# Will this change to a Trainium2 kernel pass its check?

The kernel runs 3 model parts in a row (tinyllama, hgrn, minicpm2) on the 8 cores of one Trainium2 chip. It is written with Tile and Bass and kept as a source tree under src/, which a build step joins into one file. The check builds it, runs it in the instruction-level simulator with the race detector on, and compares the outputs with a reference. The source before the change passes.

## The change

~~~diff
--- a/src/common/arena.py
+++ b/src/common/arena.py
@@ -1,12 +1,12 @@
 from src.common.types import BF16, F32, U8
 AREAS = {
     "const": 7168,
-    "ring": 112640,
+    "ring": 111360,
     "early": 20480,
-    "flow": 9216,
+    "flow": 10496,
     "mix": 12288,
     "entry": 12416,
-    "parts": 12416,
+    "parts": 12288,
     "tail": 7424,
     "work": 18432,
 }
--- a/src/common/consts.py
+++ b/src/common/consts.py
@@ -18,7 +18,7 @@
     def identity(self):
         cx, nc = self.cx, self.cx.nc
         here = self.load(self.eye32, np.eye(128))
-        cx.dve.tick(nc.vector.memset(self.minus_half[:], -0.5))
+        self.half_ready = cx.dve.tick(nc.vector.memset(self.minus_half[:], -0.5))
         cx.hold(nc.vector, here)
         self.ready = cx.dve.tick(nc.vector.tensor_copy(self.eye[:], self.eye32[:]))
     def masks(self):
--- a/src/common/exchange.py
+++ b/src/common/exchange.py
@@ -1,5 +1,5 @@
 from src.common.order import Mark
-from src.common.types import I32
+from src.common.types import F32, I32
 class Exchange:
     ARRIVALS = 16
     def __init__(self, cx):
@@ -16,8 +16,12 @@
         end = Mark(done, pool.remote_dma_broadcast_local_sem_inc)
         self.sent.append((name, end))
         return Mark(arrived, self.ARRIVALS)
+    def open(self):
+        cx, t = self.cx, self.cx.consts.minus_half
+        every = cx.arena.tile("const", "hello", [128, 8, 1], F32)
+        self.opened = self.gather("hello", every[:], t[:], cx.consts.half_ready)
     def ends(self, *kinds):
         return [end for name, end in self.sent if name.startswith(kinds)]
     def finish(self):
-        self.cx.hold(self.cx.nc.gpsimd, *self.ends(""))
+        self.cx.hold(self.cx.nc.gpsimd, self.opened, *self.ends(""))
 
--- a/src/common/stream.py
+++ b/src/common/stream.py
@@ -8,6 +8,9 @@
         for x in self.shape[1:]:
             n *= x
         return -(-n // 32) * 32
+class Gate:
+    def __init__(self, mark):
+        self.mark = mark
 class Stream:
     SEMS = 14
     def __init__(self, cx, loads):
@@ -29,8 +32,11 @@
             head = hi
     def advance(self):
         cx, nc = self.cx, self.cx.nc
-        while self.queue and (callable(self.queue[0]) or all(y.freed for y in self.queue[0].after)):
+        while self.queue and self._may_go(self.queue[0]):
             x = self.queue.pop(0)
+            if isinstance(x, Gate):
+                cx.hold(nc.sync, x.mark())
+                continue
             if callable(x):
                 x()
                 continue
@@ -48,7 +54,10 @@
                 nc.sync.dma_start(out=part(x.tile), in_=source).then_inc(self.sems[k], 16)
                 self.counts[k] += 16
             x.mark = Mark(self.sems[k], self.counts[k])
+    def _may_go(self, x):
+        return x.mark() is not None if isinstance(x, Gate) else callable(x) or all(y.freed for y in x.after)
     def get(self, name):
+        self.advance()
         x = self.loads[name]
         assert x.mark is not None, f"{name} has not been sent for"
         return x.tile, x.mark
--- a/src/hgrn/ffn_out.py
+++ b/src/hgrn/ffn_out.py
@@ -12,10 +12,6 @@
     cx.hold(nc.vector, m, s.x1[i])
     s.y1[i] = cx.dve.tick(nc.vector.tensor_tensor(p.y1[i][:], bank.f[:, 0:OWN], p.x1[:, i, :], ALU.add))
     cx.arena.wide.give(bank, s.y1[i])
-def send_rows(cx, s):
-    p = s.p
-    for i in range(3):
-        s.y0all[i] = cx.exchange.gather(f"y0r{i}", p.y0all[i][:], p.y0[i][:], s.y0[i])
-    for i in range(3):
-        s.y1all[i] = cx.exchange.gather(f"y1r{i}", p.y1all[i][:], p.y1[i][:], s.y1[i])
+def send_rows(cx, s, i):
+    s.y1all[i] = cx.exchange.gather(f"y1r{i}", s.p.y1all[i][:], s.p.y1[i][:], s.y1[i])
 
--- a/src/hgrn/plan.py
+++ b/src/hgrn/plan.py
@@ -6,11 +6,11 @@
     p.b_f, p.b_o = tile("const", "b_f2", [128, 2], F32), tile("const", "b_o2", [128, 192])
     p.cols = tile("const", "cols2", [128, 16], F32)
     p.y0T = [tile("entry", f"y0T{i}", [128, 8, 258], at=4128 * i) for i in three]
-    p.mixed = [tile("mix", f"mixed2_{i}", [128, 8, 192], at=4096 * i) for i in three]
-    p.x1all = [tile("parts", f"x1all2_{i}", [128, 8, 258], at=4128 * i) for i in three]
-    p.parts = [tile("mix", f"parts2_{i}", [128, 8, 192], at=4096 * i) for i in three]
-    p.y0all = [tile("entry", f"y0all{i}", [128, 8, 256], at=4128 * i) for i in three]
-    p.y1all = [tile("parts", f"y1all{i}", [128, 8, 192], at=4128 * i) for i in three]
+    p.y0all = [tile("mix", f"y0all{i}", [128, 8, 256], at=4096 * i) for i in three]
+    p.mixed = [tile("parts", f"mixed2_{i}", [128, 8, 192], at=4096 * i) for i in three]
+    p.x1all = [tile("entry", f"x1all2_{i}", [128, 8, 258], at=4128 * i) for i in three]
+    p.parts = [tile("parts", f"parts2_{i}", [128, 8, 192], at=4096 * i) for i in three]
+    p.y1all = [tile("entry", f"y1all{i}", [128, 8, 192], at=4128 * i) for i in three]
     p.gate = tile("work", "gate_a", [128, 3, 128], F32, at=8192), tile("work", "gate_b", [64, 3, 128], F32, at=9728)
     p.soft = tile("work", "soft_a", [128, 3, 128], F32, at=11264), tile("work", "soft_b", [64, 3, 128], F32, at=12800)
     p.hid = [tile("work", f"hid2_{i}", [128, 512], at=14336 + 1024 * i) for i in three]
--- a/src/hgrn/weights.py
+++ b/src/hgrn/weights.py
@@ -18,7 +18,7 @@
     return [r for n in ("g_a", "b_u", "b_f", "g_m") for r in own_rows("h_" + n, ins[n])]
 def bias(cx, p):
     sem = cx.tc.alloc_semaphore("b_o2_in")
-    cx.nc.sync.dma_start(out=p.b_o[:], in_=cx.inputs("hgrn")["b_o"][:].partition_broadcast(128)).then_inc(sem, 16)
+    cx.nc.gpsimd.dma_start(out=p.b_o[:], in_=cx.inputs("hgrn")["b_o"][:].partition_broadcast(128)).then_inc(sem, 16)
     p.b_o_in = Mark(sem, 16)
 def forget_bias(cx, s):
     cx.hold(cx.nc.vector, s.vectors.ready)
--- a/src/minicpm2/weights.py
+++ b/src/minicpm2/weights.py
@@ -24,7 +24,7 @@
     nc, ins = cx.nc, cx.inputs("minicpm2")
     sem = cx.tc.alloc_semaphore("minicpm2_rotary")
     for j, n in enumerate(("cos", "sin")):
-        nc.sync.dma_start(out=p.cs[:, j, :], in_=ins[n].rearrange("o e -> (o e)").partition_broadcast(N)).then_inc(sem, 16)
+        nc.scalar.dma_start(out=p.cs[:, j, :], in_=ins[n].rearrange("o e -> (o e)").partition_broadcast(N)).then_inc(sem, 16)
     p.cs_in = Mark(sem, 32)
 def shape_rotary(cx, p):
     dve = cx.nc.vector
--- a/src/schedule.py
+++ b/src/schedule.py
@@ -3,7 +3,7 @@
 from src.common.consts import Consts
 from src.common.context import Context
 from src.common.order import run, step, weave
-from src.common.stream import Stream
+from src.common.stream import Gate, Stream
 from src.common.vectors import Vectors
 from src.hgrn import ffn_in as h_in, ffn_out as h_out, gates as h_gates, output as h_output, plan as h_plan, weights as h_weights
 from src.minicpm2 import cache as m_cache, entry as m_entry, ffn as m_ffn, output as m_output, plan as m_plan, project as m_project, scores as m_scores, values as m_values, weights as m_weights
@@ -22,44 +22,57 @@
     t, h, m = SimpleNamespace(), SimpleNamespace(), SimpleNamespace()
     ti, hi, mi = cx.inputs("tinyllama"), cx.inputs("hgrn"), cx.inputs("minicpm2")
     cx.consts = Consts(cx)
-    late = t_weights.late_rows(cx, ti) + h_weights.late_rows(hi) + m_weights.late_rows(mi)
-    vectors = Vectors(cx, "late", late, cx.nc.sync)
+    vectors = Vectors(cx, "late", h_weights.late_rows(hi) + m_weights.late_rows(mi), cx.nc.scalar)
+    t.own = Vectors(cx, "own_g", t_weights.own_rows(cx, ti), cx.nc.gpsimd)
     t.gains = Vectors(cx, "gains", [(f"t_g_a{k}", ()) for k in range(16)], cx.nc.scalar, ti["g_a"].rearrange("(g n) -> g n", g=4), step=4)
     t.vectors = h.vectors = m.vectors = vectors
-    small = [lambda: t_weights.rotary(cx, t.p), vectors.load, lambda: h_weights.bias(cx, h.p), lambda: m_weights.rotary(cx, m.p)]
-    loads = t_weights.loads(cx, ti)
-    cx.stream = Stream(cx, loads[:6] + small + loads[6:] + h_weights.loads(hi) + m_weights.loads(mi))
+    gate = lambda d, i: Gate(lambda: d.get(i))
+    tl, hl, ml = t_weights.loads(cx, ti), h_weights.loads(hi), m_weights.loads(mi)
+    t.x1all, t.y0T, h.mixed, h.x1all, h.parts = {}, {}, {}, {}, {}
+    rotary = lambda: t_weights.rotary(cx, t.p)
+    cx.stream = Stream(cx, [*tl[:6], rotary, *tl[6:10], gate(t.x1all, 1), tl[10], *hl[:3], gate(t.y0T, 2), hl[3], gate(h.mixed, 0), hl[4], gate(h.mixed, 2), *ml[:3], gate(h.x1all, 2), *ml[3:]])
     t.p = t_plan.plan(cx)
     h.p = h_plan.plan(cx, t.p)
     m.p = m_plan.plan(cx, h.p)
-    for s, names in ((t, "r hT projected turned v qkT p_read pT_read attended mixT mixed x1 x1_turned x1all hid parts down y0T y0"), (h, "s mixed x1 x1_turned x1all hid parts y1 y0all y1all")):
+    for s, names in ((t, "r hT projected turned v qkT p_read pT_read attended mixT mixed x1 x1_turned hid parts down y0 y0all"), (h, "s x1 x1_turned hid y1 y1all")):
         for n in names.split():
             setattr(s, n, {})
     t.glu_done, t.next = None, h.p
-    h.y0T, h.y0, h.trailed, h.done, h.gate_free = t.y0T, t.y0, [None, None], [None, None], [None, None]
+    h.y0all, h.y0T, h.y0, h.trailed, h.done, h.gate_free = t.y0all, t.y0T, t.y0, [None, None], [None, None], [None, None]
     return t, h, m
 def body(cx, t, h, m):
     three = range(3)
     t.vectors.clear()
+    t.own.clear()
     cx.stream.advance()
     cx.consts.identity()
     t.gains.load()
     cx.consts.masks()
+    t.vectors.load()
+    m_weights.rotary(cx, m.p)
+    cx.exchange.open()
     t.gains.turn()
     for i in three:
         t_entry.entry(cx, t, i)
     t_weights.shape_rotary(cx, t.p)
     projects, attends, outputs, x1s, ins, outs, y0s = ([f(cx, t, i) for i in three] for f in (t_project.project, t_attend.attend, t_output.output, t_output.finish, t_in.ffn_in, t_out.ffn_out, t_out.finish))
+    t.own.load()
+    t_weights.own_columns(cx, t.p)
+    h_weights.bias(cx, h.p)
     step(*projects[:2])
     run(projects[0])
     step(projects[2])
     run(projects[1])
+    weave(attends[0], projects[2])
+    step(attends[1], attends[1])
+    run(outputs[0], attends[1])
     t.vectors.turn()
-    weave(attends[0], projects[2])
-    weave(outputs[0], attends[1])
-    weave(outputs[1], attends[2])
+    t.own.turn()
+    step(attends[2], attends[2])
+    run(outputs[1])
     step(x1s[0])
-    weave(outputs[2], x1s[0])
+    weave(attends[2], x1s[0])
+    run(outputs[2])
     step(x1s[1])
     t_in.join_columns(cx, t)
     weave(ins[0], x1s[1])
@@ -83,8 +96,8 @@
     weave(gates[1], y0s[2])
     h.msg_free = cx.exchange.ends("y0")
     h.flow_free = [t.y0[2]]
-    weave(h_output.output(cx, h, 0, 0, *part), m_cache.turn_keys(cx, m))
-    weave(h_output.output(cx, h, 1, 1, *part))
+    run(h_output.output(cx, h, 0, 0, *part))
+    run(h_output.output(cx, h, 1, 1, *part))
     run(gates[2])
     step(x1s[0])
     weave(h_output.output(cx, h, 2, 0, *cx.exchange.ends("s0")), x1s[0])
@@ -103,9 +116,11 @@
     m.early_free = [h.x1[2]]
     m_entry.entry(cx, m)
     m_project.clear_queries(cx, m)
-    h_out.finish(cx, h, 0)
-    h_out.finish(cx, h, 1)
-    h_out.send_rows(cx, h)
+    run(m_cache.turn_keys(cx, m))
+    for i in three[:2]:
+        h_out.finish(cx, h, i)
+    for i in three:
+        h_out.send_rows(cx, h, i)
     m_project.project(cx, m)
     m_scores.scores(cx, m)
     m_values.values(cx, m)
--- a/src/tinyllama/ffn_out.py
+++ b/src/tinyllama/ffn_out.py
@@ -23,4 +23,5 @@
     out = turn_out(cx, y, 256, p.y0m[i], s.vectors.col("h_g_a", 2), end, s.vectors.ready)
     stat = squares(cx, p.junk[:, 0:NEXT], y[:, 0:NEXT], p.y0m[i][:].bitcast(F32)[:, 128:129], end)
     s.y0T[i] = cx.exchange.gather(f"y0t{i}", s.next.y0T[i][:], p.y0m[i][:], out, stat)
+    s.y0all[i] = cx.exchange.gather(f"y0r{i}", s.next.y0all[i][:], y[:])
 
--- a/src/tinyllama/output.py
+++ b/src/tinyllama/output.py
@@ -12,17 +12,14 @@
         cx.stream.free("wo", cx.pe.now())
 def finish(cx, s, i):
     nc, p = cx.nc, s.p
-    xown, here = cx.stream.get("xown")
     bank, m = add_parts(cx, p.mixed[i], slice(0, T), s.mixed[i])
-    cx.hold(nc.vector, m, here, s.x1_turned.get(i - 2))
+    cx.hold(nc.vector, m, p.xown_in, s.x1_turned.get(i - 2))
     xb = p.xb[i % 2]
-    b = cx.dve.tick(nc.vector.tensor_tensor(xb[:], bank.f[:, 0:256], xown[:, i, :], ALU.add))
-    s.x1[i] = cx.dve.tick(nc.vector.tensor_tensor(p.x1[:, i, :], bank.f[:, 0:256], xown[:, i, :], ALU.add))
+    b = cx.dve.tick(nc.vector.tensor_tensor(xb[:], bank.f[:, 0:256], p.xown[:, i, :], ALU.add))
+    s.x1[i] = cx.dve.tick(nc.vector.tensor_tensor(p.x1[:, i, :], bank.f[:, 0:256], p.xown[:, i, :], ALU.add))
     cx.arena.wide.give(bank, s.x1[i])
-    if i == 2:
-        cx.stream.free("xown", s.x1[i])
     yield
-    end = turn_out(cx, xb, 256, p.x1m[i], s.vectors.col("t_g_m", 2), b, s.vectors.ready)
+    end = turn_out(cx, xb, 256, p.x1m[i], s.own.col("t_g_m", 2), b, s.own.ready)
     s.x1_turned[i] = cx.pe.now()
     stat = squares(cx, p.junk[:], p.x1[:, i, :], p.x1m[i][:].bitcast(F32)[:, 128:129], s.x1[i])
     s.x1all[i] = cx.exchange.gather(f"x1{i}", p.x1all[i][:], p.x1m[i][:], end, stat)
--- a/src/tinyllama/plan.py
+++ b/src/tinyllama/plan.py
@@ -23,9 +23,10 @@
     p.x1m = [tile("flow", f"x1m{i}", [128, 258]) for i in three]
     p.y0 = [tile("flow", f"y0_{i}", [128, 256]) for i in three]
     p.xb = [tile("flow", f"xb{i}", [128, 256]) for i in range(2)]
+    p.xown = tile("flow", "xown", [128, 3, 256])
     p.mixed = [tile("mix", f"mixed{i}", [128, 8, 256]) for i in three]
     p.x1all = [tile("entry", f"x1all{i}", [128, 8, 258]) for i in three]
-    p.parts = [tile("parts", f"parts{i}", [128, 8, 256], at=4128 * i) for i in three]
+    p.parts = [tile("parts", f"parts{i}", [128, 8, 256]) for i in three]
     p.wide_junk = tile("entry", "wide_junk", [128, 2048], at=0)
     p.stage = [tile("work", f"stage{i}", [128, 8, 256]) for i in range(2)]
     p.p = [tile("work", f"p{h}", [128, 384]) for h in range(4)]
--- a/src/tinyllama/weights.py
+++ b/src/tinyllama/weights.py
@@ -8,7 +8,6 @@
     x = [Load(f"x{i}", [128, D], [(lambda t: t[:], ins["x"][T * i : T * i + T, :])]) for i in range(TILES)]
     view = lambda n: ins[n].rearrange("(g p j) n -> p g (j n)", p=128, j=STEP)
     qkv = [Load(n, [128, 16, w], [(lambda t: t[:].rearrange("p (g j) n -> p g (j n)", j=STEP), view(n))]) for n, w in (("w_q", QUERY), ("w_k", KEYS), ("w_v", KEYS))]
-    rows = ins["x"].rearrange("(i p) n -> p i n", p=T)
     gu = [Load(n, [128, 16, FF], _rows_of_x1(ins[n])) for n in ("w_gate", "w_up")]
     down = ins["w_down"][0 : 128 * WHOLE, :].rearrange("(k p) n -> p k n", p=128)
     return [
@@ -17,15 +16,9 @@
         x[1],
         x[2],
         Load("wo", [128, 2, D], plain(ins["w_o"])),
-        Load("xown", [128, TILES, OWN], _own_columns(cx, rows)),
         *gu,
         Load("gu_half", [128, 16, 2 * HALF], []),
         Load("wd", [128, WHOLE + 1, D], [(lambda t: t[:, 0:WHOLE, :], down), (lambda t: t[0:HALF, WHOLE, :], ins["w_down"][128 * WHOLE : FF, :])]),
-    ]
-def _own_columns(cx, v):
-    return [
-        (lambda t: t[:, :, 0:NEXT], lambda e: v[:, :, bass.ds(cx.pid(e) * NEXT, NEXT)]),
-        (lambda t: t[:, :, NEXT:OWN], lambda e: v[:, :, bass.ds(cx.pid(e) * REST + NEXT_D, REST)]),
     ]
 def _rows_of_x1(w):
     first, rest = w[0:NEXT_D, :].rearrange("(c r) n -> r c n", r=NEXT), w[NEXT_D:D, :].rearrange("(c r) n -> r c n", r=REST)
@@ -35,12 +28,18 @@
         (lambda t: cut(t)[0:64, :, 1], first[128:NEXT]),
         (lambda t: cut(t)[64:128, :, 1], rest),
     ]
-def late_rows(cx, ins):
+def own_rows(cx, ins):
     g = ins["g_m"]
     return [
         ("t_g_m", [(slice(0, 128), lambda e: g[bass.ds(cx.pid(e) * NEXT, 128)])]),
         ("t_g_m+", [(slice(0, 64), lambda e: g[bass.ds(cx.pid(e) * NEXT + 128, 64)]), (slice(64, 128), lambda e: g[bass.ds(cx.pid(e) * REST + NEXT_D, 64)])]),
     ]
+def own_columns(cx, p):
+    pool, sem = cx.nc.gpsimd, cx.tc.alloc_semaphore("xown_in")
+    x, pid = cx.inputs("tinyllama")["x"].rearrange("(i p) n -> p i n", p=T), cx.pid(cx.nc.gpsimd)
+    pool.dma_start(out=p.xown[:, :, 0:NEXT], in_=x[:, :, bass.ds(pid * NEXT, NEXT)]).then_inc(sem, 16)
+    pool.dma_start(out=p.xown[:, :, NEXT:OWN], in_=x[:, :, bass.ds(pid * REST + NEXT_D, REST)]).then_inc(sem, 16)
+    p.xown_in = Mark(sem, 32)
 def rotary(cx, p):
     ins, sem = cx.inputs("tinyllama"), cx.tc.alloc_semaphore("tinyllama_rotary")
     for j, n in enumerate(("cos", "sin")):
~~~

## Review

The memory placement must be known, since the change moves 1280 bytes from ring to flow and makes parts 128 bytes smaller. How does src/common/arena.py turn an area and an offset into an address?

~~~text
$ cat -n src/common/arena.py | sed -n '1,50p'
1	from src.common.types import BF16, F32, U8
2	AREAS = {
3	    "const": 7168,
4	    "ring": 112640,
5	    "early": 20480,
6	    "flow": 9216,
7	    "mix": 12288,
8	    "entry": 12416,
9	    "parts": 12416,
10	    "tail": 7424,
11	    "work": 18432,
12	}
13	class Bank:
14	    def __init__(self, tensor):
15	        self.tensor, self.f, self.h = tensor, tensor[:], tensor[:].bitcast(BF16)
16	class Ring:
17	    def __init__(self, banks):
18	        self.left = [(b, ()) for b in banks]
19	    def take(self):
20	        return self.left.pop(0)
21	    def give(self, bank, *marks):
22	        self.left.append((bank, marks))
23	class Arena:
24	    def __init__(self, nc, stack):
25	        self.nc, self.placed = nc, []
26	        pad = -nc.sbuf_base % 32
27	        base = nc.sbuf_base + pad
28	        self.slab = stack.enter_context(nc.sbuf_tensor("arena", [128, pad + sum(AREAS.values())], U8))
29	        self.start, self.end, self.used = {}, {}, {}
30	        for name, size in AREAS.items():
31	            self.start[name], self.end[name], self.used[name] = base, base + size, base
32	            base += size
33	        self.banks = [Bank(stack.enter_context(nc.psum_tensor(f"bank{i}", [128, 512], F32))) for i in range(8)]
34	        self.small, self.wide = Ring(self.banks[0:2]), Ring(self.banks[2:8])
35	    def tile(self, area, name, shape, dtype=BF16, at=None):
36	        size = (4 if dtype == F32 else 2) * _product(shape[1:])
37	        offset = self.used[area] if at is None else self.start[area] + at
38	        assert offset + size <= self.end[area], f"{name}: {size} bytes at {offset - self.start[area]} of area {area}"
39	        if at is None:
40	            self.used[area] = -(-(offset + size) // 32) * 32
41	        t = self.nc.alloc_sbuf_tensor_at(name, list(shape), dtype, offset=offset)
42	        self.placed.append(t)
43	        return t
44	    def reuse(self, area, at=0):
45	        self.used[area] = self.start[area] + at
46	def _product(xs):
47	    n = 1
48	    for x in xs:
49	        n *= x
50	    return n
~~~

The arena packs its areas in sequence. How does src/common/stream.py place loads in the ring, and which queue issues them?

~~~text
$ cat -n src/common/stream.py | sed -n '1,57p'
1	from src.common.order import Mark
2	class Load:
3	    def __init__(self, name, shape, pieces):
4	        self.name, self.shape, self.pieces = name, shape, pieces
5	        self.after, self.freed, self.mark, self.tile = [], None, None, None
6	    def bytes(self):
7	        n = 2
8	        for x in self.shape[1:]:
9	            n *= x
10	        return -(-n // 32) * 32
11	class Stream:
12	    SEMS = 14
13	    def __init__(self, cx, loads):
14	        self.cx, self.queue = cx, list(loads)
15	        loads = [x for x in loads if isinstance(x, Load)]
16	        self.loads = {x.name: x for x in loads}
17	        self.sems = [cx.tc.alloc_semaphore(f"stream{k}") for k in range(self.SEMS)]
18	        self.counts, self.sent = [0] * self.SEMS, 0
19	        size = cx.arena.end["ring"] - cx.arena.start["ring"]
20	        head, live = 0, []
21	        for x in loads:
22	            if head + x.bytes() > size:
23	                head = 0
24	            lo, hi = head, head + x.bytes()
25	            x.after = [y for a, b, y in live if a < hi and lo < b]
26	            left = [(a, min(b, lo), y) for a, b, y in live if a < lo] + [(max(a, hi), b, y) for a, b, y in live if b > hi]
27	            live = left + [(lo, hi, x)]
28	            x.tile = cx.arena.tile("ring", x.name, x.shape, at=lo)
29	            head = hi
30	    def advance(self):
31	        cx, nc = self.cx, self.cx.nc
32	        while self.queue and (callable(self.queue[0]) or all(y.freed for y in self.queue[0].after)):
33	            x = self.queue.pop(0)
34	            if callable(x):
35	                x()
36	                continue
37	            if not x.pieces:
38	                x.mark = [m for y in x.after for m in y.freed]
39	                continue
40	            k = self.sent % self.SEMS
41	            self.sent += 1
42	            if self.counts[k]:
43	                cx.hold(nc.sync, Mark(self.sems[k], self.counts[k]))
44	            for y in x.after:
45	                cx.hold(nc.sync, *y.freed)
46	            for part, source in x.pieces:
47	                source = source(nc.sync) if callable(source) else source
48	                nc.sync.dma_start(out=part(x.tile), in_=source).then_inc(self.sems[k], 16)
49	                self.counts[k] += 16
50	            x.mark = Mark(self.sems[k], self.counts[k])
51	    def get(self, name):
52	        x = self.loads[name]
53	        assert x.mark is not None, f"{name} has not been sent for"
54	        return x.tile, x.mark
55	    def free(self, name, *marks):
56	        self.loads[name].freed = marks
57	        self.advance()
~~~

How does src/common/exchange.py send a gather, and which marks does it hold?

~~~text
$ cat -n src/common/exchange.py | sed -n '1,22p'
1	from src.common.order import Mark
2	from src.common.types import I32
3	class Exchange:
4	    ARRIVALS = 16
5	    def __init__(self, cx):
6	        self.cx, self.sent = cx, []
7	    def gather(self, name, every, mine, *after):
8	        return self._send(name, every, mine, after, repeat="R p f -> S p R f")
9	    def scatter(self, name, every, mine, *after):
10	        return self._send(name, every, mine, after, rearrange="R p (S f) -> S p R f")
11	    def _send(self, name, every, mine, after, **pattern):
12	        cx, pool = self.cx, self.cx.nc.gpsimd
13	        arrived, done = (cx.tc.alloc_semaphore(f"{name}_{end}") for end in ("in", "out"))
14	        cx.hold(pool, *after)
15	        pool.remote_dma_broadcast_einops(every.bitcast(I32), mine.bitcast(I32), remote_sem=arrived, local_sem=done, **pattern)
16	        end = Mark(done, pool.remote_dma_broadcast_local_sem_inc)
17	        self.sent.append((name, end))
18	        return Mark(arrived, self.ARRIVALS)
19	    def ends(self, *kinds):
20	        return [end for name, end in self.sent if name.startswith(kinds)]
21	    def finish(self):
22	        self.cx.hold(self.cx.nc.gpsimd, *self.ends(""))
~~~

The change adds tile xown to area flow and moves the parts tiles. Which tiles lie in flow, mix, entry and parts by src/tinyllama/plan.py?

~~~text
$ cat -n src/tinyllama/plan.py | sed -n '1,33p'
1	from types import SimpleNamespace
2	from src.common.types import F32
3	def plan(cx):
4	    tile, three = cx.arena.tile, range(3)
5	    p = SimpleNamespace()
6	    p.cs = tile("const", "cs", [128, 3, 2, 32])
7	    p.cos, p.sin = tile("const", "cosf", [128, 3, 64], F32), tile("const", "sinf", [128, 3, 64], F32)
8	    p.cols = tile("const", "cols", [128, 32], F32)
9	    p.junk = tile("early", "junk", [128, 256], F32)
10	    p.hT = [tile("early", f"hT{i}", [128, 16, 128]) for i in three]
11	    p.qkT = tile("early", "qkT", [128, 3, 384])
12	    p.v = tile("early", "v", [128, 3, 64])
13	    p.first, p.second = (tile("early", n, [128, 5, 64], F32) for n in ("first", "second"))
14	    p.rot = [tile("early", f"rot{i}", [128, 6, 64]) for i in range(2)]
15	    cx.arena.reuse("early", 1024)
16	    p.glu = [tile("early", f"glu{i}", [128, 512], F32) for i in three]
17	    p.row = [tile("early", f"row{i}", [128, 128], F32) for i in three]
18	    cx.arena.reuse("early", 13312)
19	    p.hid = [tile("early", f"hid{i}", [128, 768]) for i in three]
20	    p.y0m = [tile("early", f"y0m{i}", [128, 258]) for i in three]
21	    p.mixT = [tile("flow", f"mixT{i}", [128, 256]) for i in three]
22	    p.x1 = tile("flow", "x1", [128, 3, 256], F32)
23	    p.x1m = [tile("flow", f"x1m{i}", [128, 258]) for i in three]
24	    p.y0 = [tile("flow", f"y0_{i}", [128, 256]) for i in three]
25	    p.xb = [tile("flow", f"xb{i}", [128, 256]) for i in range(2)]
26	    p.mixed = [tile("mix", f"mixed{i}", [128, 8, 256]) for i in three]
27	    p.x1all = [tile("entry", f"x1all{i}", [128, 8, 258]) for i in three]
28	    p.parts = [tile("parts", f"parts{i}", [128, 8, 256], at=4128 * i) for i in three]
29	    p.wide_junk = tile("entry", "wide_junk", [128, 2048], at=0)
30	    p.stage = [tile("work", f"stage{i}", [128, 8, 256]) for i in range(2)]
31	    p.p = [tile("work", f"p{h}", [128, 384]) for h in range(4)]
32	    p.pT = [tile("work", f"pT{h}", [128, 384]) for h in range(4)]
33	    return p
~~~

The change swaps the second model's tiles between areas mix, entry and parts. Which other tiles and offsets does src/hgrn/plan.py place in those areas?

~~~text
$ cat -n src/hgrn/plan.py | sed -n '1,28p'
1	from types import SimpleNamespace
2	from src.common.types import F32
3	def plan(cx, before):
4	    tile, three, arena = cx.arena.tile, range(3), cx.arena
5	    p = SimpleNamespace(junk=before.junk, glu=before.glu, row=before.row, y0=before.y0)
6	    p.b_f, p.b_o = tile("const", "b_f2", [128, 2], F32), tile("const", "b_o2", [128, 192])
7	    p.cols = tile("const", "cols2", [128, 16], F32)
8	    p.y0T = [tile("entry", f"y0T{i}", [128, 8, 258], at=4128 * i) for i in three]
9	    p.mixed = [tile("mix", f"mixed2_{i}", [128, 8, 192], at=4096 * i) for i in three]
10	    p.x1all = [tile("parts", f"x1all2_{i}", [128, 8, 258], at=4128 * i) for i in three]
11	    p.parts = [tile("mix", f"parts2_{i}", [128, 8, 192], at=4096 * i) for i in three]
12	    p.y0all = [tile("entry", f"y0all{i}", [128, 8, 256], at=4128 * i) for i in three]
13	    p.y1all = [tile("parts", f"y1all{i}", [128, 8, 192], at=4128 * i) for i in three]
14	    p.gate = tile("work", "gate_a", [128, 3, 128], F32, at=8192), tile("work", "gate_b", [64, 3, 128], F32, at=9728)
15	    p.soft = tile("work", "soft_a", [128, 3, 128], F32, at=11264), tile("work", "soft_b", [64, 3, 128], F32, at=12800)
16	    p.hid = [tile("work", f"hid2_{i}", [128, 512], at=14336 + 1024 * i) for i in three]
17	    p.stage = [tile("work", f"stage2_{i}", [128, 8, 192], at=3072 * i) for i in range(2)]
18	    arena.reuse("early", 13312)
19	    p.trail = [tile("early", f"trail{i}", [128, 2, 128], F32) for i in range(2)]
20	    p.sm = [tile("early", f"sm{i}", [128, 256]) for i in three]
21	    p.xb = [tile("early", f"xb2_{i}", [128, 192]) for i in range(2)]
22	    arena.reuse("early", 17920)
23	    p.x1m = [tile("early", f"x1m2_{i}", [128, 258]) for i in three]
24	    arena.reuse("flow")
25	    p.x1 = tile("flow", "x1_2", [128, 3, 192], F32)
26	    p.res = tile("flow", "res2", [128, 3, 192], F32)
27	    p.y1 = [tile("flow", f"y1_{i}", [128, 192]) for i in three]
28	    return p
~~~

The plans put y0all over t.mixed in mix, h.mixed over t.parts in parts, h.x1all over y0T in entry; flow ends at 10336 of 10496 bytes. Which tiles does src/tinyllama/output.py write before a send?

~~~text
$ cat -n src/tinyllama/output.py | sed -n '1,28p'
1	from src.common.norm import squares
2	from src.common.pipes import turn_out
3	from src.common.reduce import add_parts, groups_of, send_partial
4	from src.common.types import ALU, F32
5	from src.tinyllama.config import NEXT, REST, T
6	def output(cx, s, i):
7	    p = s.p
8	    w, here = cx.stream.get("wo")
9	    lhs = [p.mixT[i][:, 128 * k : 128 * k + 128] for k in range(2)]
10	    s.mixed[i] = yield from send_partial(cx, f"mix{i}", p.stage[i % 2], p.mixed[i], groups_of(NEXT, REST), lhs, [w[:, k, :] for k in range(2)], here, s.mixT[i], *cx.exchange.ends(f"mix{i - 2}"))
11	    if i == 2:
12	        cx.stream.free("wo", cx.pe.now())
13	def finish(cx, s, i):
14	    nc, p = cx.nc, s.p
15	    xown, here = cx.stream.get("xown")
16	    bank, m = add_parts(cx, p.mixed[i], slice(0, T), s.mixed[i])
17	    cx.hold(nc.vector, m, here, s.x1_turned.get(i - 2))
18	    xb = p.xb[i % 2]
19	    b = cx.dve.tick(nc.vector.tensor_tensor(xb[:], bank.f[:, 0:256], xown[:, i, :], ALU.add))
20	    s.x1[i] = cx.dve.tick(nc.vector.tensor_tensor(p.x1[:, i, :], bank.f[:, 0:256], xown[:, i, :], ALU.add))
21	    cx.arena.wide.give(bank, s.x1[i])
22	    if i == 2:
23	        cx.stream.free("xown", s.x1[i])
24	    yield
25	    end = turn_out(cx, xb, 256, p.x1m[i], s.vectors.col("t_g_m", 2), b, s.vectors.ready)
26	    s.x1_turned[i] = cx.pe.now()
27	    stat = squares(cx, p.junk[:], p.x1[:, i, :], p.x1m[i][:].bitcast(F32)[:, 128:129], s.x1[i])
28	    s.x1all[i] = cx.exchange.gather(f"x1{i}", p.x1all[i][:], p.x1m[i][:], end, stat)
~~~

The finish stage of src/tinyllama/output.py and of ffn_out.py both send with gather. For y0, which lines of src/tinyllama/ffn_out.py write it, which marks does the y0t send hold, and when are t.parts read by add_parts?

~~~text
$ cat -n src/tinyllama/ffn_out.py | sed -n '1,25p'
1	from src.common.norm import squares
2	from src.common.pipes import turn_out
3	from src.common.reduce import add_parts, groups_of, send_partial
4	from src.common.types import ALU, F32
5	from src.tinyllama.config import HALF, NEXT, REST, T, WHOLE
6	def ffn_out(cx, s, i):
7	    p = s.p
8	    w, here = cx.stream.get("wd")
9	    hid = [p.hid[i][:, T * k : T * k + T] for k in range(WHOLE)] + [p.hid[i][0:HALF, T * WHOLE : T * WHOLE + T]]
10	    rows = [w[:, k, :] for k in range(WHOLE)] + [w[0:HALF, WHOLE, :]]
11	    s.parts[i] = yield from send_partial(cx, f"part{i}", p.stage[i % 2], p.parts[i], groups_of(NEXT, REST), hid, rows, here, s.hid[i], *cx.exchange.ends(f"part{i - 2}", "mix"))
12	    s.down[i] = cx.pe.now()
13	    if i == 2:
14	        cx.stream.free("wd", s.down[i])
15	def finish(cx, s, i):
16	    nc, p = cx.nc, s.p
17	    bank, m = add_parts(cx, p.parts[i], slice(0, T), s.parts[i])
18	    y = p.y0[i]
19	    cx.hold(nc.vector, m, s.x1[i])
20	    s.y0[i] = end = cx.dve.tick(nc.vector.tensor_tensor(y[:], bank.f[:, 0:256], p.x1[:, i, :], ALU.add))
21	    cx.arena.wide.give(bank, end)
22	    yield
23	    out = turn_out(cx, y, 256, p.y0m[i], s.vectors.col("h_g_a", 2), end, s.vectors.ready)
24	    stat = squares(cx, p.junk[:, 0:NEXT], y[:, 0:NEXT], p.y0m[i][:].bitcast(F32)[:, 128:129], end)
25	    s.y0T[i] = cx.exchange.gather(f"y0t{i}", s.next.y0T[i][:], p.y0m[i][:], out, stat)
~~~

The h.x1all tiles now arrive in area entry over y0T. Which instructions of src/hgrn/gates.py read y0T, and with which marks?

~~~text
$ cat -n src/hgrn/gates.py | sed -n '1,67p'
1	from src.common.norm import gathered_root, row
2	from src.common.pipes import chain
3	from src.common.types import ACT, ALU
4	from src.common.rows import join_halves
5	from src.hgrn.config import D, HALF, OWN, T, operand
6	def join_columns(cx, s):
7	    w, here = cx.stream.get("yuf")
8	    half, room = cx.stream.get("yu_half")
9	    for j in range(2):
10	        cx.hold_pool(here, *room)
11	        s.half = cx.pool.tick(cx.nc.gpsimd.tensor_copy(half[:, :, HALF * j : HALF * j + HALF], w[:, :, OWN * j + 128 : OWN * j + OWN]))
12	def gates(cx, s, i):
13	    nc, p = cx.nc, s.p
14	    w, here = cx.stream.get("yuf")
15	    half, _ = cx.stream.get("yu_half")
16	    x, arrived = p.y0T[i], s.y0T[i]
17	    cols = p.cols[:, 3 * (i % 2) : 3 * (i % 2) + 3]
18	    joined = join_halves(cx, x[:], T, T, arrived)
19	    r = gathered_root(cx, cols, x[:], 8, D, 128, arrived)
20	    (a, free_a), (b, free_b) = cx.arena.wide.take(), cx.arena.wide.take()
21	    tiles = operand(x)
22	    marks = []
23	    for j in range(5):
24	        out = a.f[:, T * j : T * j + T] if j < 3 else b.f[0 : (128, HALF)[j - 3], T * (j - 3) : T * (j - 2)]
25	        c = OWN * j if j < 3 else 2 * OWN + 128
26	        block = (lambda k: half[:, k, :]) if j == 3 else (lambda k: w[:, k, c : c + (128 if j < 3 else HALF)])
27	        inst = chain(cx, out, [(block(k), tiles[k]) for k in range(12)], {0: [s.half if j == 3 else here, arrived, *(free_a if j < 3 else free_b)], 8: [joined]})
28	        marks.append(cx.pe.tick(inst))
29	        if j == 1:
30	            line = row(cx, p.row[i][:], cols[:, 2:3], r)
31	        if j == 2:
32	            _recur(cx, s, i, 0, a.f[:, 0:384].rearrange("p (j t) -> p j t", t=T), None, line, marks[2])
33	            cx.arena.wide.give(a, s.gated)
34	        if j < 4:
35	            yield
36	    if i == 2:
37	        cx.stream.free("yuf", marks[4])
38	        cx.stream.free("yu_half", marks[4])
39	    f = b.f
40	    _recur(cx, s, i, 1, f[0:64, 0:T], (f[64:128, 0:T], f[0:64, T : 2 * T]), line, marks[4])
41	    cx.arena.wide.give(b, s.gated)
42	    s.s[i] = s.done[0], s.done[1]
43	def _recur(cx, s, i, h, y, uf, line, mark):
44	    nc, p, rows = cx.nc, s.p, (128, 64)[h]
45	    gate, soft, tick = p.gate[h], p.soft[h], cx.dve.tick
46	    r = p.row[i][:]
47	    cx.hold(nc.vector, mark, line, s.gate_free[h])
48	    if uf is None:
49	        m = tick(nc.vector.tensor_tensor(gate[:], y, r.unsqueeze(1).to_broadcast([128, 3, T]), ALU.mult))
50	    else:
51	        tick(nc.vector.tensor_tensor(gate[:, 0, :], y, r[0:64], ALU.mult))
52	        tick(nc.vector.tensor_tensor(gate[:, 1, :], uf[0], r[64:128], ALU.mult))
53	        m = tick(nc.vector.tensor_tensor(gate[:, 2, :], uf[1], r[0:64], ALU.mult))
54	    s.gated = m
55	    cx.hold(nc.scalar, m, s.b_f)
56	    th = cx.act.tick(nc.scalar.activation(soft[:, 0, :], gate[:, 2, :], ACT.Tanh, bias=p.b_f[0:rows, h : h + 1], scale=0.5))
57	    side = cx.act.tick(nc.scalar.activation(gate[:, 0, :], gate[:, 0, :], ACT.Silu))
58	    cx.hold(nc.vector, th)
59	    keep = tick(nc.vector.tensor_scalar(soft[:, 1, :], soft[:, 0, :], 0.5, 0.5, ALU.mult, ALU.add))
60	    lose = tick(nc.vector.tensor_scalar(soft[:, 2, :], soft[:, 0, :], -0.5, 0.5, ALU.mult, ALU.add))
61	    cx.hold(nc.vector, lose)
62	    feed = tick(nc.vector.scalar_tensor_tensor(gate[:, 1, :], gate[:, 1, :], s.vectors.col("h_b_u", 2)[0:rows, h : h + 1], soft[:, 2, :], ALU.add, ALU.mult))
63	    trail, last = p.trail[i % 2][0:rows, h, :], p.trail[(i - 1) % 2][0:rows, h, T - 1 : T]
64	    cx.hold(nc.vector, feed, s.trailed[h], *(s.trail_free if i == 0 else ()))
65	    s.trailed[h] = tick(nc.vector.tensor_tensor_scan(trail, soft[:, 1, :], gate[:, 1, :], last if i else 0.0, ALU.mult, ALU.add))
66	    cx.hold(nc.vector, s.trailed[h], side)
67	    s.done[h] = s.gate_free[h] = tick(nc.vector.tensor_tensor(p.sm[i][0:rows, T * h : T * h + T], trail, gate[:, 0, :], ALU.mult))
~~~

The h.mixed scatter now lands over t.parts in area parts, and the gates on h.mixed in the stream need its marks. What does src/hgrn/output.py send, when does it set s.mixed and s.x1all, and what must come first?

~~~text
$ cat -n src/hgrn/output.py | sed -n '1,32p'
1	from src.common.norm import squares
2	from src.common.pipes import turn_out
3	from src.common.reduce import add_parts, groups_of, send_partial
4	from src.common.types import ALU, F32
5	from src.hgrn.config import HALF, OWN, T
6	def output(cx, s, i, slot, *free):
7	    p = s.p
8	    w, here = cx.stream.get("wo2")
9	    lhs = [p.sm[i][:, 0:T], p.sm[i][0:HALF, T : 2 * T]]
10	    s.mixed[i] = yield from send_partial(cx, f"s{i}", p.stage[slot], p.mixed[i], groups_of(OWN), lhs, [w[:, 0, :], w[0:HALF, 1, :]], here, *s.s[i], *free)
11	    if i == 2:
12	        cx.stream.free("wo2", cx.pe.now())
13	def finish(cx, s, i):
14	    nc, p = cx.nc, s.p
15	    cx.hold_pool(s.y0[i], p.b_o_in, *s.flow_free)
16	    res = cx.pool.tick(nc.gpsimd.tensor_tensor(p.res[:, i, :], p.y0[i][:, 0:OWN], p.b_o[:], ALU.add))
17	    if i == 0:
18	        for t in range(3):
19	            cx.hold_pool(*s.msg_free)
20	            s.x1m_clear = cx.pool.tick(nc.gpsimd.memset(p.x1m[t][64:128, T : 2 * T], 0.0))
21	    bank, m = add_parts(cx, p.mixed[i], slice(0, T), s.mixed[i])
22	    xb = p.xb[i % 2]
23	    cx.hold(nc.vector, m, res, s.x1_turned.get(i - 2))
24	    b = cx.dve.tick(nc.vector.tensor_tensor(xb[:], bank.f[:, 0:OWN], p.res[:, i, :], ALU.add))
25	    s.x1[i] = cx.dve.tick(nc.vector.tensor_tensor(p.x1[:, i, :], bank.f[:, 0:OWN], p.res[:, i, :], ALU.add))
26	    cx.arena.wide.give(bank, s.x1[i])
27	    yield
28	    cx.hold(nc.scalar, *s.msg_free)
29	    end = turn_out(cx, xb, OWN, p.x1m[i], s.vectors.col("h_g_m", 2), b)
30	    s.x1_turned[i] = cx.pe.now()
31	    stat = squares(cx, p.junk[:, 0:OWN], p.x1[:, i, :], p.x1m[i][:].bitcast(F32)[:, 128:129], s.x1[i])
32	    s.x1all[i] = cx.exchange.gather(f"x1_2{i}", p.x1all[i][:], p.x1m[i][:], end, stat, s.x1m_clear)
~~~

The gates chain leads from y0T through marks[4] and s.done to the scatter of src/hgrn/output.py, and s.mixed is the mark of the arrivals that exchange.py line 18 returns once the send is issued. The partial sums decide when t.mixed, t.parts and h.mixed are read before the moved arrivals. How do add_parts and send_partial in src/common/reduce.py read the parts and hold the sends?

~~~text
$ cat -n src/common/reduce.py | sed -n '1,33p'
1	from src.common.types import ACT
2	def groups_of(own, rest=0):
3	    out = [(slice(2 * own * j, 2 * own * (j + 1)), lambda t, j=j: t[:, 2 * j : 2 * j + 2, 0:own], own) for j in range(4)]
4	    if rest:
5	        out.append((slice(8 * own, 8 * (own + rest)), lambda t: t[:, :, own : own + rest], rest))
6	    return out
7	def send_partial(cx, name, stage, every, groups, lhs, weights, *after):
8	    nc, pe, ends = cx.nc, cx.nc.tensor, []
9	    for j, (cols, part, shape) in enumerate(groups):
10	        bank, free = cx.arena.wide.take()
11	        cx.hold(pe, *free, *after)
12	        width = cols.stop - cols.start
13	        for k, (lhsT, w) in enumerate(zip(lhs, weights)):
14	            inst = pe.matmul(bank.f[:, 0:width], lhsT, w[:, cols], start=k == 0, stop=k == len(lhs) - 1)
15	        m = cx.pe.tick(inst)
16	        src = bank.f[:, 0:width].rearrange("p (c n) -> p c n", n=shape)
17	        if j % 2:
18	            cx.hold(nc.vector, m, *after)
19	            end = cx.dve.tick(nc.vector.tensor_copy(part(stage), src))
20	        else:
21	            cx.hold(nc.scalar, m, *after)
22	            end = cx.act.tick(nc.scalar.activation(part(stage), src, ACT.Copy))
23	        cx.arena.wide.give(bank, end)
24	        ends.append(end)
25	        yield
26	    return cx.exchange.scatter(name, every[:], stage[:].rearrange("p c n -> p (c n)"), *ends)
27	def add_parts(cx, every, rows, arrived):
28	    pe, n = cx.nc.tensor, every.shape[2]
29	    bank, free = cx.arena.wide.take()
30	    cx.hold(pe, *free, arrived, cx.consts.ready)
31	    for c in range(8):
32	        inst = pe.matmul(bank.f[0 : rows.stop - rows.start, 0:n], cx.consts.eye[:, rows], every[:, c, :], start=c == 0, stop=c == 7)
33	    return bank, cx.pe.tick(inst)
~~~

reduce.py reads the parts on PE. The y0r send names no mark and relies on the y0t holds. Which waits does turn_out in src/common/pipes.py carry from y0's writer to its mark?

~~~text
$ cat -n src/common/pipes.py | sed -n '1,27p'
1	from src.common.types import ACT
2	def chain(cx, out, pairs, waits=None):
3	    pe, last = cx.nc.tensor, len(pairs) - 1
4	    for k, (lhsT, rhs) in enumerate(pairs):
5	        if waits and k in waits:
6	            cx.hold(pe, *waits[k])
7	        inst = pe.matmul(out, lhsT, rhs, start=k == 0, stop=k == last)
8	    return inst
9	def turn(cx, blocks, *after):
10	    pe, bank = cx.nc.tensor, cx.arena.small.take()
11	    bank, free = bank
12	    cx.hold(pe, *free, cx.consts.ready, *after)
13	    for out, in_ in blocks:
14	        k = in_.shape[0]
15	        lo = in_.base_partition()
16	        inst = pe.transpose(out(bank.h), in_, cx.consts.eye[lo : lo + k, lo : lo + k])
17	    return bank, cx.pe.tick(inst)
18	def turn_out(cx, x, width, out, gains, *after):
19	    nc, n = cx.nc, x.shape[0]
20	    widths = [min(128, width - 128 * b) for b in range(-(-width // 128))]
21	    bank, mark = turn(cx, [(lambda h, b=b, w=w: h[0:w, n * b : n * b + n], x[:, 128 * b : 128 * b + w]) for b, w in enumerate(widths)], *after)
22	    cx.hold(nc.scalar, mark)
23	    for b, w in enumerate(widths):
24	        inst = nc.scalar.activation(out[0:w, n * b : n * b + n], bank.h[0:w, n * b : n * b + n], ACT.Copy, scale=gains[0:w, b : b + 1])
25	        end = cx.act.tick(inst)
26	    cx.arena.small.give(bank, end)
27	    return end
~~~

pipes.py lines 11 to 25 showed that the transpose waits for its marks, the ACT copy for the transpose, and the returned mark follows, so y0t's holds also cover y0r's read of y0. What result does the check give for the moved tiles, gates and hello send?

## Verdict

1. The change moves y0all over t.mixed, h.mixed and h.parts over t.parts, h.x1all and y1all over y0T, gates the stream, uses other queues and adds hello.
2. Remote overwrites: slots match at 4096 or 4128 bytes. A core reads t.mixed i (reduce.py 32) before x1 i leaves, and y0r i needs parts i from every core. Scatter s i needs gates i, after y0T i, which each core sends after reading t.parts i. h.x1all i needs s i, which follows the gates' reads (gates.py 18, 19, 27).
3. The y0r send names no mark; y0t's holds on out and stat come first on Pool, and pipes.py 11 to 25 carry y0's writer.
4. xown ends at 10336 of 10496 bytes in flow; h tiles there end at 5760.
5. Gates: each sync wait is issued after its mark exists, and get advances the queue.
6. Open: the library's rule for a 4-byte broadcast and the ffn_in files were not read. The hello size weighs most; it likely passes.

Forecast: passes.

## The check

~~~text
tile_stack_tinyllama_hgrn_minicpm2.py: 44 modules, 1413 lines
Relative error of output 0 in the simulator: 4.346e-03
Relative error of output 1 in the simulator: 6.054e-03
Relative error of output 2 in the simulator: 5.971e-03
1 passed
~~~

## What the pass rests on

The changed kernel passed, with relative errors up to 6.054e-03 over the three outputs. The early y0r send has no wait of its own against the readers of y0T, so the separate area for y0all likely carries the safety. Does the kernel fail when y0all returns to area entry?

The buffer choice guarded is y0all in area mix, over t.mixed, which each core has read before it sends x1. The send y0r i follows y0t i at once on Pool, with no wait for the gates that read y0T i. With y0all back in entry at 4128 bytes per slot, both arrivals land on the same bytes with nothing to order them, so the y0r write should race with the y0t write or with the gates' reads of y0T.

~~~diff
--- a/src/hgrn/plan.py
+++ b/src/hgrn/plan.py
@@ -6,7 +6,7 @@
     p.b_f, p.b_o = tile("const", "b_f2", [128, 2], F32), tile("const", "b_o2", [128, 192])
     p.cols = tile("const", "cols2", [128, 16], F32)
     p.y0T = [tile("entry", f"y0T{i}", [128, 8, 258], at=4128 * i) for i in three]
-    p.y0all = [tile("mix", f"y0all{i}", [128, 8, 256], at=4096 * i) for i in three]
+    p.y0all = [tile("entry", f"y0all{i}", [128, 8, 256], at=4128 * i) for i in three]
     p.mixed = [tile("parts", f"mixed2_{i}", [128, 8, 192], at=4096 * i) for i in three]
     p.x1all = [tile("entry", f"x1all2_{i}", [128, 8, 258], at=4128 * i) for i in three]
     p.parts = [tile("parts", f"parts2_{i}", [128, 8, 192], at=4096 * i) for i in three]
~~~

Data race: the build should succeed, and the run likely stops with RaceCondition on area entry, between the y0r arrival in y0all and the y0t arrival or a read of y0T in the same slot.

~~~text
tile_stack_tinyllama_hgrn_minicpm2.py: 44 modules, 1413 lines
E   concourse.bass_interp.WorkerRaceCondition: Worker process crashed during simulation: 2 (exit code 1), 3 (exit code 1), 4 (exit code 1), 5 (exit code 1), 7 (exit code 1), 8 (exit code 1)
E   Worker 2 raised bass_rust.RaceCondition: Multi-core race on timed_kernel/y0all0_194: prior op issued by core 2, current op issued by core 3 (detected on core 1)
E   WRITE(timed_kernel/y0all0_194) without proper synchronization with prior op WRITE(timed_kernel/y0T0_191) that updates y0t0_in to 2, but this WRITE only waited on y0t0_in >= 0.
E   Prior Instruction I-1607 :  PL RemoteDMABroadcastHostgenTriggerAnt wait:S[act]>=72 out=[dt.int32@timed_kernel/y0T0_191_set:[[1032, 128], [1, 1032]]] in=[dt.int32@timed_kernel/y0m0_152_set:[[129, 128], [1, 129]]] contiguous_bytes=516 remote_sem=145 remote_sem_name=y0t0_in local_sem_update=SyncUpdate(sync_type='semaphore', id=146, ant_name='y0t0_out', update_mode='sem-add-imm', update_value=16, update_reg=None) src_stride_d=0 src_stride_i=262144 src_stride_j=0 dst_stride_s=516 dst_stride_i=262144 dst_stride_j=0 dim_i=128 dim_j=1 dst_shared=False cce=0 cce_dtype=0 replica_group_size=8 port_peer_only=False  layer=timed_kernel
E   Current Instruction I-1608 :  PL RemoteDMABroadcastHostgenTriggerAnt out=[dt.int32@timed_kernel/y0all0_194_set:[[1024, 128], [1, 1024]]] in=[dt.int32@timed_kernel/y0_0_162_set:[[128, 128], [1, 128]]] contiguous_bytes=512 remote_sem=147 remote_sem_name=y0r0_in local_sem_update=SyncUpdate(sync_type='semaphore', id=148, ant_name='y0r0_out', update_mode='sem-add-imm', update_value=16, update_reg=None) src_stride_d=0 src_stride_i=262144 src_stride_j=0 dst_stride_s=512 dst_stride_i=262144 dst_stride_j=0 dim_i=128 dim_j=1 dst_shared=False cce=0 cce_dtype=0 replica_group_size=8 port_peer_only=False  layer=timed_kernel
E   Prior WRITE AP: PhysicalAccessPattern(ap=[[1032, 128], [1, 129]], offset=258, dtype=dt.int32, dynamic_ap_info=None, memref='timed_kernel/y0T0_191', memsetref='timed_kernel/y0T0_191_set', shape_register=None, bass_ap=None)
E   Current WRITE AP: PhysicalAccessPattern(ap=[[1024, 128], [1, 128]], offset=384, dtype=dt.int32, dynamic_ap_info=None, memref='timed_kernel/y0all0_194', memsetref='timed_kernel/y0all0_194_set', shape_register=None, bass_ap=None)
E   Shadow view of prior WRITE:503
E   Shadow view of current WRITE:884
E   Prior Instruction Traceback:
E     File "test_sim_stack_tinyllama_hgrn_minicpm2.py", line 1161, in test_tile_stack_tinyllama_hgrn_minicpm2
E       _rtest()
E     File "test_sim_stack_tinyllama_hgrn_minicpm2.py", line 867, in test_tile_stack_tinyllama_hgrn_minicpm2
E       _ret = tile_stack_tinyllama_hgrn_minicpm2_kernel(tc, ins, outs)
E     File "src/main.py:6, in tile_stack_tinyllama_hgrn_minicpm2_kernel
E       schedule__build(tc, ins, outs)
E     File "src/schedule.py:18, in schedule__build
E       schedule__body(cx, t, h, m)
E     File "src/schedule.py:85, in schedule__body
E       common_order__weave(outs[1], y0s[0])
E     File "src/common/order.py:32, in common_order__weave
E       if next(left[0], left) is left:
E     File "src/tinyllama/ffn_out.py:25, in tinyllama_ffn_out__finish
E       s.y0T[i] = cx.exchange.gather(f"y0t{i}", s.next.y0T[i][:], p.y0m[i][:], out, stat)
E     File "src/common/exchange.py:8, in gather
E       return self._send(name, every, mine, after, repeat="R p f -> S p R f")
E     File "src/common/exchange.py:15, in _send
E       pool.remote_dma_broadcast_einops(every.bitcast(common_types__I32), mine.bitcast(common_types__I32), remote_sem=arrived, local_sem=done, **pattern)
E     File "concourse/bass.py", line 830, in remote_dma_broadcast_einops
E   Current Instruction Traceback:
E     File "test_sim_stack_tinyllama_hgrn_minicpm2.py", line 1161, in test_tile_stack_tinyllama_hgrn_minicpm2
E       _rtest()
E     File "test_sim_stack_tinyllama_hgrn_minicpm2.py", line 867, in test_tile_stack_tinyllama_hgrn_minicpm2
E       _ret = tile_stack_tinyllama_hgrn_minicpm2_kernel(tc, ins, outs)
E     File "src/main.py:6, in tile_stack_tinyllama_hgrn_minicpm2_kernel
E       schedule__build(tc, ins, outs)
E     File "src/schedule.py:18, in schedule__build
E       schedule__body(cx, t, h, m)
E     File "src/schedule.py:85, in schedule__body
...
E       pool.remote_dma_broadcast_einops(every.bitcast(common_types__I32), mine.bitcast(common_types__I32), remote_sem=arrived, local_sem=done, **pattern)
E     File "concourse/bass.py", line 830, in remote_dma_broadcast_einops
E   (The other workers' errors are in this exception's `raised`, and on stderr.)
1 failed
~~~

## Why

In src/tinyllama/ffn_out.py the changed kernel sends y0r right after y0t, naming no mark, and src/hgrn/plan.py places its target y0all in area mix, while y0T lies in entry. The slots of y0all lie over t.mixed, which add_parts reads before x1 is sent. With y0all alone put back in entry, worker 2 raised RaceCondition: core 3's y0r0 write into y0all0 met core 2's y0t0 write into y0T0, having waited only on y0t0_in >= 0. The runs do not isolate the stream gates, the xown wait, the hello send or the other moved tiles.

In these versions y0all held in entry when y0r was sent late from send_rows, as in the source before, and in mix when y0r was sent right after y0t, but failed in entry when y0r was sent right after y0t.

Read before the verdict: src/common/arena.py:1-50, src/common/stream.py:1-57, src/common/exchange.py:1-22, src/tinyllama/plan.py:1-33, src/hgrn/plan.py:1-28, src/tinyllama/output.py:1-28, src/tinyllama/ffn_out.py:1-25, src/hgrn/gates.py:1-67, src/hgrn/output.py:1-32, src/common/reduce.py:1-33, src/common/pipes.py:1-27.
